# Will this change to a Trainium2 kernel pass its check?

The kernel runs 4 model parts in a row (deberta, fastc, griffin, zamba) on the 8 cores of one Trainium2 chip. It is written with Tile and Bass and kept as a source tree under src/, which a build step joins into one file. The check builds it, runs it in the instruction-level simulator with the race detector on, and compares the outputs with a reference. The source before the change passes.

## The change

~~~diff
--- a/src/common/exchange.py
+++ b/src/common/exchange.py
@@ -1,4 +1,15 @@
-from src.common.kit import GROUPS
+from concourse import mybir
+from concourse.libnrt import PhysicalAddress, get_dma_mask_from_physical, logical_to_physical_core_id
+from src.common.kit import CORES, GROUPS
+ROOT_ENGINES = 2
+def route_to_root(arm):
+    rank = arm.logical % CORES
+    root = logical_to_physical_core_id(arm.logical - rank, arm.node_id_4, trn_type="TRN2")
+    free = get_dma_mask_from_physical(arm.pa.phys, root)
+    usable = [e for e in range(16) if free >> e & 1]
+    first = rank * ROOT_ENGINES
+    mask = sum(1 << usable[(first + i) % len(usable)] for i in range(ROOT_ENGINES))
+    return rank, PhysicalAddress.from_phys(root), mask
 class Exchange:
     def __init__(self, kit):
         self.kit = kit
@@ -8,4 +19,13 @@
             (sem,) = cc.sems
             inc = cc.remote_dma_broadcast_einops(dst, src, remote_sem=sem, **pattern)
             cc.wait_inc(sem, inc, acquire=[dst], acquire_for_writing=[src] if reducing else [])
+    def to_root(self, buf, place, src):
+        tc = self.kit.tc
+        with tc.collective(replica_groups=GROUPS, shared_outs=[buf], sems=1, stream="root") as cc:
+            (sem,) = cc.sems
+            for arm in tc.SwitchCoreId([mybir.EngineType.Pool]):
+                rank, pa, mask = route_to_root(arm)
+                cc.remote_dma(place(rank), src, remote_sem=sem, pid=pa.pnc, routing_id=pa.rid, dma_engine_mask=mask)
+                if rank == 0:
+                    cc.wait_inc(sem, CORES * ROOT_ENGINES, acquire=[buf])
 
--- a/src/common/export.py
+++ b/src/common/export.py
@@ -1,11 +1,14 @@
 def rows(k, index, src):
     n, f = src.shape
-    buf = k.nc.dram_tensor(f"all_out{index}", [8 * n, f], src.dtype)
-    k.exchange.send(buf[:, :], src, repeat="R p f -> S (R p) f")
-    k.nc.sync.dma_start(out=k.outs[index][:, :], in_=buf[:, :])
+    buf = k.nc.dram_tensor(f"root_out{index}", [8 * n, f], src.dtype)[:, :]
+    k.exchange.to_root(buf, lambda r: buf[r * n : (r + 1) * n, :], src)
+    store(k, index, buf)
 def columns(k, index, src):
     p, a, f = src.shape
-    buf = k.nc.dram_tensor(f"all_out{index}", [a * p, 8 * f], src.dtype)
-    k.exchange.send(buf[:, :].rearrange("(a p) f -> a p f", p=p), src, repeat="R p a f -> S a p (R f)")
-    k.nc.sync.dma_start(out=k.outs[index][:, :], in_=buf[:, :])
+    buf = k.nc.dram_tensor(f"root_out{index}", [a * p, 8 * f], src.dtype)[:, :]
+    parts = buf.rearrange("(a p) f -> p a f", p=p)
+    k.exchange.to_root(buf, lambda r: parts[:, :, r * f : (r + 1) * f], src)
+    store(k, index, buf)
+def store(k, index, buf):
+    k.nc.sync.dma_start(out=k.outs[index][:, :], in_=buf, cond=k.pid < 1)
 
--- a/src/common/softmax.py
+++ b/src/common/softmax.py
@@ -7,9 +7,8 @@
     return [
         Span("sm_s", KEYS * 4, first, last, copies=3),
         Span("sm_p", KEYS * 2, first, last, copies=3),
-        Span("sm_max", 4, first, last, copies=4),
+        Span("sm_max", 4, first, last, copies=4), Span("sm_sum", 4, first, last, copies=4),
         Span("sm_pT", KT * queries * 2, first, last, copies=2),
-        Span("sm_rec", queries * 4, first, last, copies=2),
     ]
 def scores(k, banks, q, key):
     ps = banks.take([128, 1024], F32)
@@ -17,15 +16,19 @@
         k.nc.tensor.matmul(ps[:, lo:hi], lhsT=q, rhs=key[:, lo:hi], start=True, stop=True)
     return ps[:, :KEYS]
 def weigh_biased(k, raw, bias):
-    s, top, p = k.sb("sm_s", [128, KEYS], F32), k.sb("sm_max", [128, 1], F32), k.sb("sm_p", [128, KEYS], BF)
+    s, top = k.sb("sm_s", [128, KEYS], F32), k.sb("sm_max", [128, 1], F32)
     k.nc.vector.tensor_tensor_reduce(out=s[:], in0=raw, in1=bias, scale=1.0, scalar=-HUGE, op0=ALU.add, op1=ALU.max, accum_out=top[:])
     k.nc.vector.tensor_scalar(out=top[:], in0=top[:], scalar1=-1.0, scalar2=None, op0=ALU.mult)
-    k.nc.scalar.activation(out=p[:], in_=s[:], func=AF.Exp, bias=top[:], scale=1.0)
-    return p
+    return normalized(k, s[:], top)
 def weigh(k, s):
-    top, p = k.sb("sm_max", [128, 1], F32), k.sb("sm_p", [128, KEYS], BF)
+    top = k.sb("sm_max", [128, 1], F32)
     k.nc.vector.reduce_max(out=top[:], in_=s, axis=mybir.AxisListType.X, negate=True)
-    k.nc.scalar.activation(out=p[:], in_=s, func=AF.Exp, bias=top[:], scale=1.0)
+    return normalized(k, s, top)
+def normalized(k, s, neg_max):
+    p, total = k.sb("sm_p", [128, KEYS], BF), k.sb("sm_sum", [128, 1], F32)
+    k.nc.scalar.activation(out=p[:], in_=s, func=AF.Exp, bias=neg_max[:], scale=1.0, accum_out=total[:])
+    k.nc.vector.reciprocal(out=total[:], in_=total[:])
+    k.nc.vector.tensor_scalar(out=p[:], in0=p[:], scalar1=total[:], scalar2=None, op0=ALU.mult)
     return p
 def turn_weights(k, banks, p, pT, qt, on_act):
     ps = banks.take([128, KT, QT], BF)
@@ -39,9 +42,4 @@
 def mix(k, ps, values, pT, cols):
     for kt in range(KT):
         k.nc.tensor.matmul(ps, lhsT=values(kt), rhs=pT[:, kt, cols], start=kt == 0, stop=kt == KT - 1)
-def settle(k, out, ps, values_at, sums_at):
-    n = ps.shape[1]
-    rec = k.sb("sm_rec", [128, n], F32)
-    k.nc.vector.reciprocal(out=rec[values_at : values_at + 64], in_=ps[sums_at : sums_at + 64])
-    k.nc.vector.tensor_tensor(out=out, in0=ps[values_at : values_at + 64], in1=rec[values_at : values_at + 64].rearrange("p n -> p n"), op=ALU.mult)
 
--- a/src/deberta/attention.py
+++ b/src/deberta/attention.py
@@ -4,7 +4,7 @@
 from src.deberta.config import HPC, Q, RUN
 def run(k):
     sc, tr, mx = Banks(k, [0, 2], 2), Banks(k, [4, 5]), Banks(k, [6, 7])
-    out = k.sb("d_mix", [128, 2, Q])
+    ps, out = None, k.sb("d_mix", [128, 2, Q])
     k.nc.gpsimd.memset(out[64:128, 1, :], 0.0)
     for h in range(HPC):
         at = 64 * (h % 2)
@@ -14,9 +14,11 @@
             raw = softmax.scores(k, sc, q[:, qt * 128 : (qt + 1) * 128], key)
             p = softmax.weigh_biased(k, raw, k["d_bias"][:, qt, h, :])
             softmax.turn_weights(k, tr, p, pT, qt, on_act=(3 * h + qt) % 2 == 1)
-        ps = mx.take([128, Q], F32)
-        softmax.mix(k, ps[:], lambda kt: k["d_va"][:, kt, h, :], pT, slice(0, Q))
-        softmax.settle(k, out[at : at + 64, h // 2, ::-1], ps, at, 64 - at)
+        ps = ps if h == 1 else mx.take([128, Q], F32)
+        softmax.mix(k, ps[at : at + 64], lambda kt: k["d_va"][:, kt, h, :], pT, slice(0, Q))
+        if h > 0:
+            n = 128 if h == 1 else 64
+            k.nc.vector.tensor_copy(out=out[:n, h // 2, ::-1], in_=ps[:n])
     got = k.sb("d_mixr", [128, 2, 8, RUN])
     k.exchange.send(got[:], out[:], rearrange="R p h (S t) -> S p h R t")
 
--- a/src/deberta/inputs.py
+++ b/src/deberta/inputs.py
@@ -24,12 +24,15 @@
         nc.sync.dma_start(out=xs[:, a : a + 2, :], in_=rows[:, a : a + 2, :])
     k.stream.issue(1)
     k.t["d_cols_"] = cols = columns(ins)
-    cols.load(k, nc.gpsimd)
-    own = k.sb("d_xown", [OWN, D])
-    nc.gpsimd.dma_start(out=own[:], in_=x[ds(k.pid * OWN, OWN), :])
+    cols.load(k, nc.scalar)
+    vectors.load(k, "d", {"bv": ins["deberta_b_v"]}, nc.scalar)
     bias = k.sb("d_bias", [128, 3, HPC, TOKENS])
     bias_rows(k, [bias[:, qt] for qt in range(3)])
-    vectors.load(k, "d", {n: ins["deberta_" + v] for n, v in ADDS.items()}, nc.gpsimd)
+    k.stream.issue(1)
+    own = k.sb("d_xown", [OWN, D])
+    nc.sync.dma_start(out=own[:], in_=x[ds(k.pid * OWN, OWN), :])
+    vectors.load(k, "d", {n: ins["deberta_" + v] for n, v in ADDS.items() if n != "bv"}, nc.sync)
+    k.stream.issue(5)
 def turn_x(k):
     nc, xs = k.nc, k["d_x"]
     xT, xq = k.sb("d_xT", [128, KD, TOKENS]), k.sb("d_xq", [128, KD, Q])
--- a/src/deberta/plan.py
+++ b/src/deberta/plan.py
@@ -9,13 +9,13 @@
         Span("d_x", KD * D * 2, "d.in", "d.qkv"), Span("d_xT", KD * TOKENS * 2, "d.in", "d.qkv"), Span("d_xq", KD * Q * 2, "d.in", "d.qkv"),
         Span("d_xown", D * 2, "d.in", "d.out"), Span("d_xb", D * 4, "d.in", "d.out"),
         Span("d_kT", TOKENS * 2, "d.qkv", "d.attn", copies=2), Span("d_qT", Q * 2, "d.qkv", "d.attn", copies=2),
-        Span("d_va", 6 * HPC * 128 * 2, "d.qkv", "d.attn"), Span("d_bias", 3 * HPC * TOKENS * 2, "d.in", "d.attn"),
+        Span("d_va", 6 * WID * 2, "d.qkv", "d.attn"), Span("d_bias", 3 * HPC * TOKENS * 2, "d.in", "d.attn"),
         Span("d_mix", 2 * Q * 2, "d.attn", "d.out"), Span("d_mixr", 8 * 2 * RUN * 2, "d.attn", "d.out"),
         Span("d_y", D * 4, "d.out", "d.out"), Span("d_n", D * 2, "d.out", "d.mlp"), Span("d_hT", KD * 96 * 2, "d.out", "d.mlp"),
         Span("d_x1", D * 4, "d.out", "d.end", copies=2), Span("d_hid", KF * 96 * 2, "d.mlp", "d.mlp"),
         Span("d_y2", D * 4, "d.end", "d.end"), Span("d_n2", D * 4, "d.end", "d.end", copies=2), Span("y0", D * 2, "d.end", "f.ffn1"),
     ]
-    out += vectors.spans("d", {n: D for n in ADDS}, "d.in", "d.end")
+    out += vectors.spans("d", {n: WID if n == "bv" else D for n in ADDS}, "d.in", "d.end")
     out += Columns.spans("d_cols", 4 + 2 * KD + KF, "d.in", "d.qkv", "d.mlp")
     return out + softmax.spans("d.attn", "d.attn", Q) + norms.spans("d.out", "d.end")
 def columns(ins):
--- a/src/deberta/qkv.py
+++ b/src/deberta/qkv.py
@@ -21,15 +21,13 @@
         accumulate(k.nc, ps[:n], [(w[:, f, at : at + n], k["d_xq"][:, f, :]) for f in range(KD)])
         k.nc.vector.tensor_scalar(out=qT[:n], in0=ps[:n], scalar1=cols.at(f"bq{i}")[:n], scalar2=0.125, op0=ALU.add, op1=ALU.mult)
 def values(k, w):
-    va = k.sb("d_va", [128, 6, HPC, 128])
-    k.nc.gpsimd.memset(va[:], 1.0)
+    va = k.sb("d_va", [128, 6, WID])
     banks = Banks(k, [6, 7])
     for t in range(6):
         ps = banks.take([128, WID], F32)
         accumulate(k.nc, ps[:], [(k["d_xT"][:, f, t * 128 : (t + 1) * 128], w[:, f, 2 * WID : 3 * WID]) for f in range(KD)])
-        for h in range(HPC):
-            at = 64 if h == 1 else 0
-            k.nc.vector.tensor_tensor(out=va[:, t, h, at : at + 64], in0=ps[:, h * 64 : h * 64 + 64], in1=k["d_bv"][:, h * 64 : h * 64 + 64], op=ALU.add)
+        k.nc.vector.tensor_tensor(out=va[:, t, :], in0=ps[:], in1=k["d_bv"][:], op=ALU.add)
+    k.t["d_va"] = va[:].rearrange("p t (h e) -> p t h e", h=HPC)
 def run(k):
     w, cols = k.stream.get("d_qkv"), k["d_cols_"]
     keys(k, w, cols)
--- a/src/fastc/attention.py
+++ b/src/fastc/attention.py
@@ -15,8 +15,8 @@
             p = softmax.weigh(k, s)
             softmax.turn_weights(k, tr, p, pT, qt, on_act=qt != 1)
         ps = mx.take([128, HALF], F32)
-        softmax.mix(k, ps[:], lambda kt: k["f_va"][:, kt, :], pT, slice(0, HALF))
-        softmax.settle(k, out[:, 4 * half : 4 * half + 4, :OWN], ps, 0, 64)
+        softmax.mix(k, ps[:64], lambda kt: k["f_va"][:, kt, :], pT, slice(0, HALF))
+        nc.vector.tensor_copy(out=out[:, 4 * half : 4 * half + 4, :OWN], in_=ps[:64].rearrange("p (s t) -> p s t", s=4))
     left, right = slice(OWN, OWN + EDGE), slice(OWN + EDGE, WIN)
     for dst, src in (((slice(1, 8), left), (slice(0, 7), slice(OWN - EDGE, OWN))), ((0, left), (7, slice(OWN - EDGE, OWN))),
                      ((slice(0, 7), right), (slice(1, 8), slice(0, EDGE))), ((7, right), (0, slice(0, EDGE)))):
--- a/src/fastc/inputs.py
+++ b/src/fastc/inputs.py
@@ -5,13 +5,13 @@
 def load(k):
     nc, ins = k.nc, k.ins
     k.t["f_cols_"] = cols = columns(ins)
-    cols.load(k, nc.gpsimd)
-    vectors.load(k, "f", {n: ins["fastc_" + v] for n, v in ADDS.items()} | {"bv": ins["fastc_b_v"]}, nc.gpsimd)
+    cols.load(k, nc.sync)
+    vectors.load(k, "f", {n: ins["fastc_" + v] for n, v in ADDS.items()} | {"bv": ins["fastc_b_v"]}, nc.sync)
     for name in ("cos", "sin"):
         raw = k.sb("f_cs", [128, 6, 128])
         k.t["f_" + name] = raw
         for b in range(4):
-            nc.gpsimd.dma_start(out=raw[:, :, 32 * b : 32 * b + 32], in_=ins["fastc_" + name].rearrange("(a p) e -> p a e", p=128))
+            nc.sync.dma_start(out=raw[:, :, 32 * b : 32 * b + 32], in_=ins["fastc_" + name].rearrange("(a p) e -> p a e", p=128))
     sign = k.sb("f_sign", [128, 2], F32)
     for q, (c, s) in enumerate(((0.125, -0.125), (0.125, 0.125), (1.0, -1.0), (1.0, 1.0))):
         nc.gpsimd.memset(sign[32 * q : 32 * q + 32, 0:1], c)
--- a/src/fastc/plan.py
+++ b/src/fastc/plan.py
@@ -15,7 +15,7 @@
         s("f_sign", 8, "d.in", "d.qkv"), s("f_mask", 40, "d.in", "f.conv"), s("f_side", 8, "d.in", "f.conv"),
         s("f_perm", WIN * 2, "d.in", "f.conv"), s("f_diag", TAPS * KD * 256, "d.in", "f.conv"),
         s("f_rot", 384 * 4, "f.qkv", copies=4), s("f_qT", TOKENS * 2, "f.qkv", "f.attn"), s("f_kT", TOKENS * 2, "f.qkv", "f.attn"),
-        s("f_va", 6 * 256, "f.qkv", "f.attn"), s("f_mix", 8 * WIN * 2, "f.attn", "f.out"), s("f_mixr", 8 * WIN * 2, "f.attn", "f.out"),
+        s("f_va", 6 * HD * 2, "f.qkv", "f.attn"), s("f_mix", 8 * WIN * 2, "f.attn", "f.out"), s("f_mixr", 8 * WIN * 2, "f.attn", "f.out"),
         s("f_x2", D * 4, "f.out", "f.ffn2"), s("f_x2b", D * 4, "f.out", "f.ffn2"), s("f_sig", KD * WIN * 4, "f.conv"), s("f_uT", KD * WIN * 2, "f.conv"),
         s("f_sT", KD * OWN * 2, "f.conv"), s("f_cv", D * 4, "f.conv"), s("f_x3", D * 4, "f.conv", "f.end"), s("f_x3b", D * 4, "f.conv", "f.end"),
         s("f_x4", D * 4, "f.end"), s("f_n5", D * 4, "f.end", copies=2), s("y1", D * 2, "f.end", "g.in"), s("f_bv", HD * 2, "d.in", "f.qkv"),
--- a/src/fastc/qkv.py
+++ b/src/fastc/qkv.py
@@ -15,11 +15,11 @@
 def edges(k):
     nc, x1 = k.nc, k["f_x1"]
     mine, every = k.sb("f_edge", [2 * EDGE, D], F32), nc.dram_tensor("f_edges", [64, D], F32)
-    nc.gpsimd.dma_start(out=mine[:EDGE], in_=x1[:EDGE])
-    nc.gpsimd.dma_start(out=mine[EDGE:], in_=x1[OWN - EDGE : OWN])
+    nc.sync.dma_start(out=mine[:EDGE], in_=x1[:EDGE])
+    nc.sync.dma_start(out=mine[EDGE:], in_=x1[OWN - EDGE : OWN])
     k.exchange.send(every[:, :], mine[:], repeat="R p f -> S (R p) f")
-    nc.gpsimd.dma_start(out=x1[OWN : OWN + EDGE], in_=every[ds((k.pid + 7) % 8 * 8 + EDGE, EDGE), :])
-    nc.gpsimd.dma_start(out=x1[OWN + EDGE : WIN], in_=every[ds((k.pid + 1) % 8 * 8, EDGE), :])
+    nc.sync.dma_start(out=x1[OWN : OWN + EDGE], in_=every[ds((k.pid + 7) % 8 * 8 + EDGE, EDGE), :])
+    nc.sync.dma_start(out=x1[OWN + EDGE : WIN], in_=every[ds((k.pid + 1) % 8 * 8, EDGE), :])
     x1b = k.sb("f_x1b", [WIN, D], F32)
     nc.gpsimd.tensor_tensor(out=x1b[:], in0=x1[:WIN], in1=k["f_bo"][:WIN], op=ALU.add)
 def project(k):
@@ -37,13 +37,12 @@
         for i, out in enumerate((qT, kT)):
             part = slice(64 * i, 64 * i + 64)
             nc.vector.tensor_tensor(out=out[:, lo : lo + HALF], in0=turned[0][part], in1=turned[1][part], op=ALU.add)
-    va = k.sb("f_va", [128, 6, 128])
-    nc.gpsimd.memset(va[:], 1.0)
+    va = k.sb("f_va", [128, 6, HD])
     banks = Banks(k, [6, 7])
     for t in range(6):
         ps = banks.take([128, HD], F32)
         accumulate(nc, ps[:], [(hall[:, f, t * 128 : (t + 1) * 128], w[:, f, 256:320]) for f in range(KD)])
-        nc.vector.tensor_tensor(out=va[:, t, :HD], in0=ps[:], in1=k["f_bv"][:], op=ALU.add)
+        nc.vector.tensor_tensor(out=va[:, t, :], in0=ps[:], in1=k["f_bv"][:], op=ALU.add)
 def run(k):
     gather(k)
     edges(k)
--- a/src/griffin/inputs.py
+++ b/src/griffin/inputs.py
@@ -5,7 +5,7 @@
 from src.griffin.plan import columns
 def load(k):
     k.t["g_cols_"] = cols = columns(k.ins)
-    cols.load(k, k.nc.gpsimd)
+    cols.load(k, k.nc.sync)
 def build(k):
     nc, cols = k.nc, k["g_cols_"]
     diagonals(k, k.sb("g_diag", [128, TAPS, 128])[:], MAIN, lambda j: cols.at("taps", j))
--- a/src/zamba/inputs.py
+++ b/src/zamba/inputs.py
@@ -6,9 +6,9 @@
 FAR = -1.0e30
 def load(k):
     k.t["z_cols_"] = cols = columns(k)
-    cols.load(k, k.nc.gpsimd)
+    cols.load(k, k.nc.sync)
     raw = k.sb("z_skip16", [128, HEADS])
-    k.nc.gpsimd.dma_start(out=raw[:], in_=k.ins["zamba_skip"].partition_broadcast(128))
+    k.nc.sync.dma_start(out=raw[:], in_=k.ins["zamba_skip"].partition_broadcast(128))
     k.nc.gpsimd.tensor_copy(out=k.sb("z_skip", [128, HEADS], F32)[:], in_=raw[:])
 def build(k):
     nc, cols = k.nc, k["z_cols_"]
~~~

## Review

The change reroutes the outputs to one root core, normalises softmax weights and moves loads to other queues. It adds accum_out to the exponent with no clear of sm_sum. Where does lib/concourse define accum_out, and does activation overwrite it or add to it?

~~~text
$ grep -rnE 'accum_out|accumulator_cmd|acc_flags' lib/concourse
(library or docs, not printed)
~~~

The first hazards are the accumulation into sm_sum, the PSUM bank that head 0 and head 1 now share, and the missing wait for the root output on other ranks. numerics/act.py lines 27 and 160 concern accum_out of an activation and remain to be read. Where does lib/concourse define collective, remote_dma, wait_inc and SwitchCoreId?

~~~text
$ grep -rnE 'def (collective|remote_dma|remote_dma_broadcast|remote_dma_broadcast_einops|wait_inc|SwitchCoreId|get_dma_mask_from_physical|logical_to_physical_core_id|from_phys)\b' lib/concourse
(library or docs, not printed)
~~~

The grep showed tile.py line 2266 for collective. How does collective allocate semaphores, streams and shared outputs?

~~~text
$ cat -n lib/concourse/tile.py | sed -n '2266,2345p'
(library or docs, not printed)
~~~

tile.py lines 2337 to 2345 say that slots come from one ring per context and that each stream has its own barrier semaphores. Which rules does the rest of this text set for reuse across streams?

~~~text
$ cat -n lib/concourse/tile.py | sed -n '2345,2424p'
(library or docs, not printed)
~~~

The earlier grep pointed to numerics/act.py for accum_out. Does the activation sum start from zero in each instruction, or from the bytes that sm_sum already holds?

~~~text
$ cat -n lib/concourse/numerics/act.py | sed -n '20,45p'
(library or docs, not printed)
~~~

numerics/act.py lines 27 to 29 close the accumulator hazard: each sum starts from zero. tile.py lines 2363 to 2367 ask for alternate barrier semaphores where transfers do not tie every core to every other, as root sends do not. Where is that enforced?

~~~text
$ grep -rnE 'alternate_barrier_sems|tie every core|refuse_unanswered|unanswered|_last_checked' lib/concourse/tile.py
(library or docs, not printed)
~~~

The list showed that tile.py line 1382 defines the refusal and that line 2550 stores a check; whether it runs without an entry was not shown. Which waits precede the ready signal, and when is that refusal armed?

~~~text
$ cat -n lib/concourse/tile.py | sed -n '2422,2501p'
(library or docs, not printed)
~~~

The class text near tile.py line 619 mentions collectives that share barrier semaphores. What does that text say about the order of signals, releases and arrivals across streams?

~~~text
$ cat -n lib/concourse/tile.py | sed -n '604,683p'
(library or docs, not printed)
~~~

tile.py lines 2423 to 2434 and 604 to 627 make the ready signal wait, among other things, for the arrivals announced so far, unless settled, on its ring slot and on the token's previous slot; on ranks 1 to 7 the latter carries no announced root arrival. Which src lines open or wait for exchanges between the four exports?

~~~text
$ grep -rnE 'exchange\.|export\.|GROUPS|k\.pid|gpsimd\.dma_start' src
src/griffin/output.py:15:    k.exchange.send(hall[:], x1g[:], repeat="R p t -> S p R t")
src/griffin/inproj.py:17:        k.exchange.send(k.sb(dst, [128, KB, 768])[:], t[:], repeat="R p k t -> S p k (R t)")
src/griffin/inproj.py:19:    nc.gpsimd.tensor_copy(out=x[:], in_=k["g_raw"][:, ds(k.pid % 4, 1), :TOKENS].rearrange("p a t -> p (a t)"))
src/griffin/mlp.py:35:    k.exchange.send(red[:], part[:], reduce="R p S t -> S p t", op=ALU.add)
src/griffin/channels.py:4:    k.exchange.send(every[:, :8, :], main[:], repeat="R p t -> S p R t")
src/griffin/channels.py:5:    k.exchange.send(every[:, 8:, :], ext[:EXT], repeat="R (g p) t -> S (R p) g t", sizes={"p": PART})
src/deberta/inputs.py:9:    half = k.pid % 2
src/deberta/inputs.py:29:    nc.gpsimd.dma_start(out=own[:], in_=x[ds(k.pid * OWN, OWN), :])
src/deberta/inputs.py:45:        mine = xT[:, f, :].rearrange("p (s i) -> p s i", s=8)[:, :, ds(k.pid % 2 * RUN, RUN)]
src/deberta/attention.py:21:    k.exchange.send(got[:], out[:], rearrange="R p h (S t) -> S p h R t")
src/schedule.py:48:    export.rows(k, 0, k["y0"][:])
src/schedule.py:57:    export.rows(k, 1, k["y1"][:])
src/schedule.py:63:    export.columns(k, 2, g_mlp.rows(k)[:])
src/schedule.py:67:    export.columns(k, 3, z_output.run(k)[:])
src/common/kit.py:5:GROUPS = [list(range(CORES))]
src/common/export.py:4:    k.exchange.send(buf[:, :], src, repeat="R p f -> S (R p) f")
src/common/export.py:9:    k.exchange.send(buf[:, :].rearrange("(a p) f -> a p f", p=p), src, repeat="R p a f -> S a p (R f)")
src/common/rms.py:18:    k.exchange.send(every[:], row[:], repeat="R p t -> S (R p) t")
src/common/exchange.py:1:from src.common.kit import GROUPS
src/common/exchange.py:7:        with self.kit.tc.collective(replica_groups=GROUPS, shared_outs=[dst], shared_ins=[src] if reducing else [], sems=1, stream=stream) as cc:
src/fastc/inputs.py:14:            nc.gpsimd.dma_start(out=raw[:, :, 32 * b : 32 * b + 32], in_=ins["fastc_" + name].rearrange("(a p) e -> p a e", p=128))
src/fastc/inputs.py:23:    nc.gpsimd.tensor_copy(out=side[:, 0:1], in_=mask[:, ds(k.pid, 1)])
src/fastc/inputs.py:24:    nc.gpsimd.tensor_copy(out=side[:, 1:2], in_=mask[:, ds(k.pid + 2, 1)])
src/fastc/attention.py:25:    k.exchange.send(got[:], out[:].rearrange("p s t -> p (s t)"), rearrange="R p (S t) -> S p R t")
src/fastc/qkv.py:14:    k.exchange.send(hall[:], hT[:], repeat="R p k t -> S p k (R t)")
src/fastc/qkv.py:18:    nc.gpsimd.dma_start(out=mine[:EDGE], in_=x1[:EDGE])
src/fastc/qkv.py:19:    nc.gpsimd.dma_start(out=mine[EDGE:], in_=x1[OWN - EDGE : OWN])
src/fastc/qkv.py:20:    k.exchange.send(every[:, :], mine[:], repeat="R p f -> S (R p) f")
src/fastc/qkv.py:21:    nc.gpsimd.dma_start(out=x1[OWN : OWN + EDGE], in_=every[ds((k.pid + 7) % 8 * 8 + EDGE, EDGE), :])
src/fastc/qkv.py:22:    nc.gpsimd.dma_start(out=x1[OWN + EDGE : WIN], in_=every[ds((k.pid + 1) % 8 * 8, EDGE), :])
src/zamba/output.py:20:    k.exchange.send(red[:], part[:], reduce="R p (S j) t -> S p j t", op=ALU.add)
src/zamba/inproj.py:10:    k.exchange.send(h[:], own, repeat="R p t -> S p R t")
src/zamba/inproj.py:13:    k.nc.gpsimd.tensor_copy(out=x[:], in_=h[:, ds((k.pid % 4) * 2, 2), :])
src/zamba/inputs.py:11:    k.nc.gpsimd.dma_start(out=raw[:], in_=k.ins["zamba_skip"].partition_broadcast(128))
src/zamba/plan.py:26:    group = (k.pid // 4) * STATE
src/zamba/plan.py:27:    at = [k.pid * CH + i * 128 for i in range(HEADS)] + [group + INNER, group + INNER + 2 * STATE]
src/zamba/plan.py:36:    z, u, wo, group = tiles("w_z"), tiles("w_u"), tiles("w_o"), (k.pid // 4) * STATE
src/zamba/plan.py:38:    out += [chunk(f"z_v{i}", [((every,) * 3, u[:, :, ds(k.pid * CH + i * CHUNK, CHUNK)])]) for i in range(2)]
~~~

The grep listed the sends and showed that exchange.py line 7 passes a stream. Which stream does the present send use by default?

~~~text
$ cat -n src/common/exchange.py | sed -n '1,10p'
1	from src.common.kit import GROUPS
2	class Exchange:
3	    def __init__(self, kit):
4	        self.kit = kit
5	    def send(self, dst, src, *, stream=None, **pattern):
6	        reducing = "reduce" in pattern
7	        with self.kit.tc.collective(replica_groups=GROUPS, shared_outs=[dst], shared_ins=[src] if reducing else [], sems=1, stream=stream) as cc:
8	            (sem,) = cc.sems
9	            inc = cc.remote_dma_broadcast_einops(dst, src, remote_sem=sem, **pattern)
10	            cc.wait_inc(sem, inc, acquire=[dst], acquire_for_writing=[src] if reducing else [])
~~~

exchange.py line 5 puts present sends in the unnamed stream. The hazard of two root barriers in one count needs the detector's view of such waits, which no line has shown yet. What does race_detector.pyi say on waits that different increments can meet?

~~~text
$ grep -rnE 'ambig|different increment|could be met|can be met|monotonic|semaphore race|SemaphoreRace|happens|unordered|not ordered' lib/concourse/race_detector.pyi
(library or docs, not printed)
~~~

The search showed SemaphoreRace at race_detector.pyi line 42 and left the detector's rule unread. Which conditions does the text around that class give for a semaphore race, as far as it states them?

~~~text
$ cat -n lib/concourse/race_detector.pyi | sed -n '1,80p'
(library or docs, not printed)
~~~

race_detector.pyi lines 44 to 49 fault, among other things, matmuls of different row tiles that write the same PSUM bank; softmax.mix uses the full 128 rows of pT for both heads. The tile.py barrier rule weighs most. Does the simulator report root barrier counts that other signals can meet?

## Verdict

1. The change sends each output to rank 0 in stream "root", rank 0 being the one arm that calls wait_inc, and normalises softmax weights before mix.
2. Before, exchange.py lines 5 to 10 broadcast in the unnamed stream and each core waited for its arrivals, so a later signal followed the sends of all cores.
3. Now ranks 1 to 7 announce no arrivals of root sends. tile.py lines 618 to 627 give "root" its own barrier semaphores and order it against the unnamed stream through a shared slot, a kept semaphore or DMA queues. Lines 2363 to 2367 ask for alternate_barrier_sems when a body does not tie every core to every other; the change does not pass it.
4. Main risk: core A passes root barrier k and issues its high-priority signal k+1 (tile.py line 2481) while core B still lacks core C's signal k. Both raise one count on B, so a semaphore race is likely. Unnamed-stream waits on Pool between the exports could order it; their scheduled order was not read, so this is open.
5. The arrival count closes: 8 cores times 2 engines is 16 (exchange diff), if each send raises the root's slot by one per engine. tile.py lines 645 to 647 give that number for a point-to-point send's completions on a local_sem slot; that arrivals count alike is likely.
6. accum_out starts at zero (numerics/act.py lines 27 to 29).
7. Still open: the conditional store, partition 64 matmul output and sync queue blocking.

Forecast: semaphore race.

## The check

~~~text
tile_stack_deberta_fastc_griffin_zamba.py: 47 modules, 1453 lines
E   concourse.bass_interp.WorkerRaceCondition: Worker process crashed during simulation: 1 (exit code 1), 2 (exit code 1), 3 (exit code 1), 4 (exit code 1), 5 (exit code 1), 6 (exit code 1), 7 (exit code 1), 8 (exit code 1)
E   Worker 1 raised bass_rust.SemaphoreRace: core 7 (I-2393) increments semaphore 254:monotonic_254 from 16 to 18 and is ordered neither after Pool (I-1159)'s wait for it >= 16 nor after core 0 (I-1152) (incremented it to 2), core 5 (I-1152) (incremented it to 4), core 4 (I-1152) (incremented it to 6), core 7 (I-1152) (incremented it to 8), core 6 (I-1152) (incremented it to 10), core 2 (I-1152) (incremented it to 12), core 1 (I-1152) (incremented it to 14), core 3 (I-1152) (incremented it to 16), which that wait counted: on hardware it may land first and be what that wait saw instead.
E   (The other workers' errors are in this exception's `raised`, and on stderr.)
1 failed
~~~

## Finding the cause

The run answered the question with a semaphore race: signal I-2393 of core 7 can meet the wait of I-1159 for 16 on monotonic_254. The earlier grep pointed to tile.py line 1917. Which rules does that part set for alternating semaphores in a named stream?

~~~text
$ cat -n lib/concourse/tile.py | sed -n '1870,1945p'
(library or docs, not printed)
~~~

tile.py lines 1870 to 1945 are to show the rules of alternation. Which instructions does check.log name by I-1152, I-1159 and I-2393, and do all reported races name monotonic_254?

~~~text
$ grep -rnE 'I-1152|I-1159|I-2393|monotonic_25' check.log
32:bass_rust.SemaphoreRace: core 7 (I-2393) increments semaphore 254:monotonic_254 from 16 to 18 and is ordered neither after Pool (I-1159)'s wait for it >= 16 nor after core 0 (I-1152) (incremented it to 2), core 5 (I-1152) (incremented it to 4), core 4 (I-1152) (incremented it to 6), core 7 (I-1152) (incremented it t
48:bass_rust.SemaphoreRace: core 6 (I-2393) increments semaphore 254:monotonic_254 from 18 to 20 and is ordered neither after Pool (I-1156)'s wait for it >= 16 nor after core 7 (I-1152) (incremented it to 2), core 5 (I-1152) (incremented it to 4), core 4 (I-1152) (incremented it to 6), core 0 (I-1152) (incremented it t
64:bass_rust.SemaphoreRace: core 7 (I-2393) increments semaphore 254:monotonic_254 from 18 to 20 and is ordered neither after Pool (I-1155)'s wait for it >= 16 nor after core 6 (I-1152) (incremented it to 2), core 5 (I-1152) (incremented it to 4), core 4 (I-1152) (incremented it to 6), core 0 (I-1152) (incremented it t
80:bass_rust.SemaphoreRace: core 7 (I-2393) increments semaphore 254:monotonic_254 from 18 to 20 and is ordered neither after Pool (I-1161)'s wait for it >= 16 nor after core 1 (I-1152) (incremented it to 2), core 5 (I-1152) (incremented it to 4), core 4 (I-1152) (incremented it to 6), core 0 (I-1152) (incremented it t
96:bass_rust.SemaphoreRace: core 7 (I-2393) increments semaphore 254:monotonic_254 from 18 to 20 and is ordered neither after Pool (I-1157)'s wait for it >= 16 nor after core 4 (I-1152) (incremented it to 2), core 5 (I-1152) (incremented it to 4), core 0 (I-1152) (incremented it to 6), core 7 (I-1152) (incremented it t
112:bass_rust.SemaphoreRace: core 7 (I-2393) increments semaphore 254:monotonic_254 from 18 to 20 and is ordered neither after Pool (I-1158)'s wait for it >= 16 nor after core 5 (I-1152) (incremented it to 2), core 4 (I-1152) (incremented it to 4), core 0 (I-1152) (incremented it to 6), core 7 (I-1152) (incremented it 
128:bass_rust.SemaphoreRace: core 7 (I-2393) increments semaphore 254:monotonic_254 from 18 to 20 and is ordered neither after Pool (I-1162)'s wait for it >= 16 nor after core 2 (I-1152) (incremented it to 2), core 5 (I-1152) (incremented it to 4), core 4 (I-1152) (incremented it to 6), core 0 (I-1152) (incremented it 
144:bass_rust.SemaphoreRace: core 7 (I-2393) increments semaphore 254:monotonic_254 from 18 to 20 and is ordered neither after Pool (I-1163)'s wait for it >= 16 nor after core 3 (I-1152) (incremented it to 2), core 5 (I-1152) (incremented it to 4), core 4 (I-1152) (incremented it to 6), core 0 (I-1152) (incremented it 
159:E   Worker 1 raised bass_rust.SemaphoreRace: core 7 (I-2393) increments semaphore 254:monotonic_254 from 16 to 18 and is ordered neither after Pool (I-1159)'s wait for it >= 16 nor after core 0 (I-1152) (incremented it to 2), core 5 (I-1152) (incremented it to 4), core 4 (I-1152) (incremented it to 6), core 7 (I-11
~~~

The log lines are to show which instructions the race names. What does the changed src/common/exchange.py hold line by line, so that the to_root collective can be tied to the barrier count?

~~~text
$ cat -n src/common/exchange.py | sed -n '1,31p'
1	from concourse import mybir
2	from concourse.libnrt import PhysicalAddress, get_dma_mask_from_physical, logical_to_physical_core_id
3	from src.common.kit import CORES, GROUPS
4	ROOT_ENGINES = 2
5	def route_to_root(arm):
6	    rank = arm.logical % CORES
7	    root = logical_to_physical_core_id(arm.logical - rank, arm.node_id_4, trn_type="TRN2")
8	    free = get_dma_mask_from_physical(arm.pa.phys, root)
9	    usable = [e for e in range(16) if free >> e & 1]
10	    first = rank * ROOT_ENGINES
11	    mask = sum(1 << usable[(first + i) % len(usable)] for i in range(ROOT_ENGINES))
12	    return rank, PhysicalAddress.from_phys(root), mask
13	class Exchange:
14	    def __init__(self, kit):
15	        self.kit = kit
16	    def send(self, dst, src, *, stream=None, **pattern):
17	        reducing = "reduce" in pattern
18	        with self.kit.tc.collective(replica_groups=GROUPS, shared_outs=[dst], shared_ins=[src] if reducing else [], sems=1, stream=stream) as cc:
19	            (sem,) = cc.sems
20	            inc = cc.remote_dma_broadcast_einops(dst, src, remote_sem=sem, **pattern)
21	            cc.wait_inc(sem, inc, acquire=[dst], acquire_for_writing=[src] if reducing else [])
22	    def to_root(self, buf, place, src):
23	        tc = self.kit.tc
24	        with tc.collective(replica_groups=GROUPS, shared_outs=[buf], sems=1, stream="root") as cc:
25	            (sem,) = cc.sems
26	            for arm in tc.SwitchCoreId([mybir.EngineType.Pool]):
27	                rank, pa, mask = route_to_root(arm)
28	                cc.remote_dma(place(rank), src, remote_sem=sem, pid=pa.pnc, routing_id=pa.rid, dma_engine_mask=mask)
29	                if rank == 0:
30	                    cc.wait_inc(sem, CORES * ROOT_ENGINES, acquire=[buf])
~~~

check.log names monotonic_254 in the eight printed races; the printed waits, I-1155 to I-1163 without I-1160, differ by worker, as core arms likely do, and tile.py lines 1890 to 1892 double the set under alternation. Which source lines does the log give for the signal and the wait?

~~~text
$ cat -n check.log | sed -n '14,66p'
14	Worker: 8, cores: [7]
15	INFO: coresim phase fork 8 workers: 0.24s wall, 0.20s cpu in this process
16	INFO: coresim phase copy 0.1 GB of inputs into 8 cores (0.4 GB used in place): 0.03s wall, 0.05s cpu in this process
17	Worker 1 failed:
32	bass_rust.SemaphoreRace: core 7 (I-2393) increments semaphore 254:monotonic_254 from 16 to 18 and is ordered neither after Pool (I-1159)'s wait for it >= 16 nor after core 0 (I-1152) (incremented it to 2), core 5 (I-1152) (incremented it to 4), core 4 (I-1152) (incremented it to 6), core 7 (I-1152) (incremented it to 8), core 6 (I-1152) (incremented it to 10), core 2 (I-1152) (incremented it to 12), core 1 (I-1152) (incremented it to 14), core 3 (I-1152) (incremented it to 16), which that wait counted: on hardware it may land first and be what that wait saw instead.
33	Worker 8 failed:
48	bass_rust.SemaphoreRace: core 6 (I-2393) increments semaphore 254:monotonic_254 from 18 to 20 and is ordered neither after Pool (I-1156)'s wait for it >= 16 nor after core 7 (I-1152) (incremented it to 2), core 5 (I-1152) (incremented it to 4), core 4 (I-1152) (incremented it to 6), core 0 (I-1152) (incremented it to 8), core 6 (I-1152) (incremented it to 10), core 2 (I-1152) (incremented it to 12), core 1 (I-1152) (incremented it to 14), core 3 (I-1152) (incremented it to 16), which that wait counted: on hardware it may land first and be what that wait saw instead.
49	Worker 7 failed:
64	bass_rust.SemaphoreRace: core 7 (I-2393) increments semaphore 254:monotonic_254 from 18 to 20 and is ordered neither after Pool (I-1155)'s wait for it >= 16 nor after core 6 (I-1152) (incremented it to 2), core 5 (I-1152) (incremented it to 4), core 4 (I-1152) (incremented it to 6), core 0 (I-1152) (incremented it to 8), core 7 (I-1152) (incremented it to 10), core 2 (I-1152) (incremented it to 12), core 1 (I-1152) (incremented it to 14), core 3 (I-1152) (incremented it to 16), which that wait counted: on hardware it may land first and be what that wait saw instead.
65	Worker 2 failed:
~~~

The printed lines of check.log give no source lines for the signal or the wait, but workers 1, 8 and 7 report the same pair of signals, I-1152 and I-2393, on monotonic_254. Does a second barrier set for the root stream take the later signal out of the earlier count?

The check names monotonic_254: a Pool wait for 16, eight I-1152 increments of 2 and a later I-2393 increment ordered neither after that wait nor after those eight. It is likely the barrier semaphore of stream "root", opened in src/common/exchange.py line 24, with I-1152 and I-2393 the ready signals of two successive root exports. Lines 26 to 30 announce arrivals on rank 0 alone, so core 7 likely sends the later signal after its own barrier wait, while another core may still lack one of the first eight signals. The later signal raises the same count and can stand in for the missing one. The change set this off by replacing the all-to-all send with to_root without alternate_barrier_sems=True, which tile.py lines 2363 to 2367 ask for.

~~~diff
--- a/src/common/exchange.py
+++ b/src/common/exchange.py
@@ -21,7 +21,7 @@
             cc.wait_inc(sem, inc, acquire=[dst], acquire_for_writing=[src] if reducing else [])
     def to_root(self, buf, place, src):
         tc = self.kit.tc
-        with tc.collective(replica_groups=GROUPS, shared_outs=[buf], sems=1, stream="root") as cc:
+        with tc.collective(replica_groups=GROUPS, shared_outs=[buf], sems=1, stream="root", alternate_barrier_sems=True) as cc:
             (sem,) = cc.sems
             for arm in tc.SwitchCoreId([mybir.EngineType.Pool]):
                 rank, pa, mask = route_to_root(arm)
~~~

The four root exports take two barrier semaphores in turn, and a core signals export k+2 after its barrier wait of export k+1, which needs the signals of all cores that have passed barrier k. The check likely passes, though the conditional store and the sync queue order remain unproven.

~~~text
tile_stack_deberta_fastc_griffin_zamba.py: 47 modules, 1453 lines
Relative error of output 0 in the simulator: 3.487e-03
Relative error of output 1 in the simulator: 4.725e-03
Relative error of output 2 in the simulator: 7.295e-03
Relative error of output 3 in the simulator: 8.427e-03
1 passed
~~~

## Why

In src/common/exchange.py, to_root opened its collectives in stream "root" without alternate_barrier_sems=True and announced arrivals on rank 0 alone. The run stopped with SemaphoreRace on monotonic_254: worker 1 reported core 7's I-2393 ordered neither after Pool's wait for 16 nor after the eight I-1152 increments which that wait counted, so the later increment could stand in for one of them. Adding alternate_barrier_sems=True at line 24, with nothing else altered, made the check pass. The printed log lines do not map these instructions to source lines, so that they are ready signals of two successive root exports is an inference which the cure supports.

In these runs, sends whose arrivals every core announced held without alternate_barrier_sems=True, whereas sends to rank 0 whose arrivals only rank 0 announced failed without it and held with it.

Read before the verdict: lib/concourse/tile.py:2266-2345, lib/concourse/tile.py:2345-2424, lib/concourse/numerics/act.py:20-45, lib/concourse/tile.py:2422-2501, lib/concourse/tile.py:604-683, src/common/exchange.py:1-10, lib/concourse/race_detector.pyi:1-80.
